# Will this change to a Trainium2 kernel pass its check?

The kernel runs 3 model parts in a row (stable3, qwenmoe, mobilellm) on the 8 cores of one Trainium2 chip. It is written with Tile and Bass and kept as a source tree under src/, which a build step joins into one file. The check builds it, runs it in the instruction-level simulator with the race detector on, and compares the outputs with a reference. The source before the change passes.

## The change

~~~diff
--- a/src/common/arena.py
+++ b/src/common/arena.py
@@ -3,13 +3,13 @@
 from src.common.kit import BF16, F32
 FIXED = {
     "tab32": ([128, WIDTH], F32), "tab16": ([128, WIDTH], BF16), "place": ([128, 4, 96], BF16), "minus_half": ([128, 12], F32),
-    "gain2": ([128, 16], F32), "gates": ([128, 4, 96], F32), "ga": ([128, 2], F32), "gm": ([128, 2], F32), "turn": ([128, 128], BF16),
+    "gain2": ([128, 16], F32), "gates": ([128, 4, 96], F32), "ga": ([128, 2], F32), "gm": ([128, 2], F32), "turn": ([128, 2, 2, 64], BF16),
     "stat": ([128, 64], F32),
     "x_all": ([96, 2560], BF16), "hid1": ([128, 7, 96], BF16), "y0": ([128, 512], BF16), "hid2": ([128, 12, 96], BF16),
     "y0_0": ([96, 512], BF16), "y0_1": ([96, 512], BF16), "y0_2": ([96, 512], BF16), "y0_3": ([96, 512], BF16), "part_o": ([96, 512], BF16),
     "got2": ([96, 896], BF16), "gots": ([96, 4, 144], BF16), "y1r": ([48, 2, 144], BF16), "got_o": ([96, 512], BF16), "y1b": ([64, 448], BF16), "y0r": ([32, 512], BF16),
     "qkv_tail": ([16, 1920], BF16), "xt": ([128, 2, 48], BF16), "xm": ([128, 2, 48], F32), "xg": ([128, 2, 48], BF16), "sq3": ([128, 2, 48], F32),
-    "p": ([128, 193], F32), "pb": ([128, 193], BF16), "pt": ([96, 2, 128], BF16), "dg": ([128, 120], BF16), "pn": ([6, 120], BF16),
+    "p": ([128, 194], F32), "pb": ([128, 4, 2, 48], BF16), "pt": ([96, 4, 128], BF16), "dg": ([128, 120], BF16), "pn": ([6, 120], BF16),
     "mt": ([64, 18, 6], BF16), "x2": ([128, 2, 48], F32), "sq4": ([128, 2, 48], F32),
     "pay": ([128, 2, 48], BF16), "ss_row": ([1, 48], F32), "rdiag": ([48, 48], F32), "r4": ([128, 48], F32), "gate4": ([128, 144], F32), "up4": ([128, 144], F32),
     "silu4": ([128, 144], F32), "hid4": ([128, 3, 48], BF16), "y2": ([48, 144], BF16),
@@ -20,7 +20,7 @@
 ZONES = {
     "low": {
         "z1": (0, [96, 2560], BF16), "ht1": (5120, [128, 20, 96], BF16), "silu1": (8960, [128, 672], F32), "part1": (11648, [96, 2048], BF16),
-        "kt": (0, [128, 18, 194], BF16), "sparse": (7008, [128, 18 * 38], BF16), "pq": (11840, [112, 962], BF16),
+        "kt": (0, [128, 36, 97], BF16), "even": (7008, [128, 36 * 32], BF16), "odd": (9312, [128, 36 * 32], BF16), "pq": (11840, [112, 962], BF16),
     },
     "high": {
         "turn_parts": (1408, [128, 2, 128], F32), "place32": (4480, [128, 4, 96], F32),
--- a/src/common/consts.py
+++ b/src/common/consts.py
@@ -1,5 +1,5 @@
 import numpy as np
-MAIN = {"ident": 128, "fold12": 32, "own6": 6}
+MAIN = {"ident": 128, "fold12": 32, "own6": 6, "parity": 2}
 SMALL = {"fold6": 32, "rows18": 128}
 MADE = {"ones": 128, "eighth": 96, "twice48": 48}
 AT, WIDTH = {}, 0
@@ -16,6 +16,7 @@
         "ident": p == q,
         "fold12": (p // 48 * 6 + p % 6 == q) & (p < 96),
         "own6": scored(p, q),
+        "parity": p % 32 // 3 % 2 == q,
         "fold6": p % 6 == q % 32,
         "rows18": scored(q, p % 6),
     }
--- a/src/common/vectors.py
+++ b/src/common/vectors.py
@@ -22,7 +22,7 @@
     nc, mem, pool = kit.nc, kit.mem, kit.lines["pool"]
     for ap in (kit.c32["ones"], kit.c16["ones"]):
         pool.inc(nc.gpsimd.memset(ap, 1.0))
-    for name in ("ga", "gm"):
+    for name in ("ga", "gm", "turn"):
         pool.inc(nc.gpsimd.memset(mem[name][:], 0.0))
     pool.wait(nc.gpsimd, pool.inc(nc.gpsimd.memset(mem["place32"][:], 0.0)))
     core = nc.gpsimd.partition_id()
@@ -60,7 +60,10 @@
             nc.vector.tensor_copy(out=mem[("ga", "gm")[c // 2]][:n, c % 2:c % 2 + 1], in_=bank[TURN][:n, 64 + c:65 + c])
         nc.vector.tensor_copy(out=mem["gain2"][:].rearrange("p (c j) -> p c j", j=4), in_=bank[TURN][:, 80:96].rearrange("p (j c) -> p c j", j=4))
         dve.wait(nc.vector, made)
-        dve.inc(nc.vector.tensor_tensor(out=mem["turn"][:], in0=parts[:, 0], in1=parts[:, 1], op=ALU.add))
+        for g in range(2):
+            own = slice(64 * g, 64 * g + 64)
+            twice = [parts[own, k, own].rearrange("p (o f) -> p o f", o=1).broadcast_to([64, 2, 64]) for k in range(2)]
+            dve.inc(nc.vector.tensor_tensor(out=mem["turn"][own, g], in0=twice[0], in1=twice[1], op=ALU.add))
         pe.wait(nc.scalar, third)
         act.inc(nc.scalar.copy(out=mem["gates"][:, 0:3, :].rearrange("p e t -> p (e t)"), in_=bank[GATES][:, 0:288]))
         lines["place"].wait(nc.scalar, lines["place"].total)
--- a/src/mobilellm/attend.py
+++ b/src/mobilellm/attend.py
@@ -1,30 +1,30 @@
 from src.common.evacuate import deal, ends
 from src.common.lines import section
 from src.mobilellm import queries, softmax
-from src.mobilellm.config import E, FLIP, MIX, PAIRS, PN, ROT, SCORES, SEQ, SS, V, row_of
+from src.mobilellm.config import E, FLIPS, MIX, PN, ROT, SCORES, SEQ, SLOTS, SS, V, row_of
 def mix(kit, shown):
     nc, mem, stream = kit.nc, kit.mem, kit.stream
     v = stream.wait(nc.tensor, "mo_v0")
-    shown[0][0].wait(nc.tensor, shown[0][1])
     ps = mem.bank[MIX]
-    for i in range(PAIRS):
-        for g in range(2):
-            for s in range(2):
-                nc.tensor.matmul(ps[64 * g:64 * g + 64, 3 * i:3 * i + 3], lhsT=v[:, 2 * i + g, E * s:E * s + E],
-                                 rhs=mem["pt"][:, s, row_of(i) + 3 * g:row_of(i) + 3 * g + 3], start=i == 0 and s == 0, stop=False,
-                                 skip_group_check=True, tile_position=(0, 64 * g))
-    shown[1][0].wait(nc.tensor, shown[1][1])
-    pn = mem["pn"][:, 0:108].rearrange("c (b g h) -> c g b h", b=SEQ, g=6)
-    cols = ps[:, 0:54].rearrange("p (b m h) -> p m b h", b=SEQ, m=3)
+    for x in range(SLOTS):
+        if x % 2 == 0:
+            shown[x // 2][0].wait(nc.tensor, shown[x // 2][1])
+        for c, m, d in ((c, m, d) for c in range(3) for m in range(3) for d in range(2)):
+            i, at = 3 * (2 * c + d) + m, 18 * c + 6 * m
+            nc.tensor.matmul(ps[64 * d:64 * d + 64, at:at + 6], lhsT=v[:, i, E * x:E * x + E], rhs=mem["pt"][:, x, row_of(i):row_of(i) + 6],
+                             start=x == at == 0, stop=False, skip_group_check=True, tile_position=(0, 64 * d))
+    shown[2][0].wait(nc.tensor, shown[2][1])
+    pn = mem["pn"][:, 0:108].rearrange("q (c d n h) -> q d n c h", c=3, d=2, n=6)
+    cols = ps[:, 0:54].rearrange("p (c n h) -> p n c h", c=3, n=6)
     for n in range(6):
-        m, g = divmod(n, 2)
-        mm = nc.tensor.matmul(cols[64 * g:64 * g + 64, m], lhsT=mem["v_new"][:SEQ, E * n:E * n + E], rhs=pn[:, n], start=False, stop=n >= 4,
-                              skip_group_check=True, tile_position=(0, 64 * g))
+        for d in range(2):
+            mm = nc.tensor.matmul(cols[64 * d:64 * d + 64, n], lhsT=mem["v_new"][:SEQ, E * n:E * n + E], rhs=pn[:, d, n], start=False, stop=n == 5,
+                                  skip_group_check=True, tile_position=(0, 64 * d))
     stream.free(mm, "mo_v0")
-    cols = ps[:, 0:54].rearrange("p (b m h) -> p m h b", b=SEQ, m=3)
-    heads = mem["mt"][:].rearrange("p (m g h) b -> p m g h b", m=3, g=2)
+    cols = ps[:, 0:54].rearrange("p (c k) -> p k c", c=3)
+    heads = mem["mt"][:].rearrange("p k (c d) -> p d k c", c=3)
     done = (kit.lines["freed"], stream.count_of("mo_v0"))
-    return deal(kit, [(*done, heads[:, :, g], cols[64 * g:64 * g + 64]) for g in range(2)])
+    return deal(kit, [(*done, heads[:, d], cols[64 * d:64 * d + 64]) for d in range(2)])
 def run(kit):
     mem = kit.mem
     with section(kit, "mo_attend") as sec:
@@ -33,8 +33,8 @@
         queries.values(kit, tokens_rooted)
         kit.fill.take(5)
         shown = softmax.turn(kit, *softmax.probabilities(kit, scored, rooted))
-        names = ("gq", "stat", "v_new", "qt", "turn", "sparse", "kt", "p", "pb", "pt", "dg", "pn", "mt", "tab16", "tab32", "minus_half")
+        names = ("gq", "stat", "v_new", "qt", "turn", "even", "odd", "kt", "p", "pb", "pt", "dg", "pn", "mt", "tab16", "tab32", "minus_half")
         mixed = mix(kit, shown)
         kit.fill.ends(sec)
-        ends(sec, mixed, *(mem[t] for t in names), *(mem.bank[b] for b in {V, SS, FLIP, ROT, SCORES, MIX, PN}))
+        ends(sec, mixed, *(mem[t] for t in names), *(mem.bank[b] for b in {V, SS, *FLIPS, ROT, SCORES, MIX, PN}))
 
--- a/src/mobilellm/config.py
+++ b/src/mobilellm/config.py
@@ -4,7 +4,8 @@
 HEADS_ALL = GROUPS * HEADS
 PAIRS = SEQ * GROUPS // 2
 BAND = 5
-PITCH = 38
+PITCH = 32
+SLOTS = 4
 KEYS = 193
 NEW = 96
 TILES = 9
@@ -21,6 +22,7 @@
 KEY_FLIP = ((0, 1), (3, 4))
 KEY_PARTS = (10, 8)
 V, SS, FLIP, ROT, SCORES, MIX, PN = 1, 2, 4, 7, 0, 2, 1
+FLIPS = (4, 3)
 def both(ap):
     return ap[:, 0:128].rearrange("p (i t) -> p i t", i=2)[:, :, 0:48]
 def loads_project(ins):
@@ -32,12 +34,12 @@
         at += width
     return out
 def loads_past(ins, name):
-    src, out, first = ins[f"mobilellm_{name}_past"].rearrange("b g (p h) e -> p (b g) (h e)", h=2), [], 0
+    src, out, first = ins[f"mobilellm_{name}_past"][:, :, :, :].flatten().rearrange("(i p f) -> p i f", p=96, f=SLOTS * E), [], 0
     for n, pairs in enumerate(KEY_PARTS if name == "k" else (PAIRS,)):
-        step, rows = (pairs, 2 * pairs) if name == "k" else (pairs // 2, 2 * pairs)
-        out.append(Load(f"mo_{name}{n}", [96, rows, 128], lambda t, first=first, step=step, rows=rows:
-                        [(t[:, i:i + step], src[:, first + i:first + i + step]) for i in range(0, rows, step)]))
-        first += rows
+        step = pairs // 2
+        out.append(Load(f"mo_{name}{n}", [96, pairs, SLOTS * E], lambda t, first=first, step=step, pairs=pairs:
+                        [(t[:, i:i + step], src[:, first + i:first + i + step]) for i in range(0, pairs, step)]))
+        first += pairs
     return out
 def loads_out(ins):
     src = ins["mobilellm_w_o"].rearrange("(k p) n -> p k n", p=E)
--- a/src/mobilellm/keys.py
+++ b/src/mobilellm/keys.py
@@ -12,18 +12,17 @@
             m = min(BANK, count - first)
             ps = mem.bank[KEY_FLIP[part][n]][:].bitcast(BF16)
             for i in range(first, first + m):
-                for half in range(2):
-                    at = 192 * (i - first) + 96 * half
-                    for g in range(2):
-                        op = nc.tensor.transpose(ps[64 * g:64 * g + 64, at:at + 96], raw[:, 2 * i + g, E * half:E * half + E],
-                                                 kit.c16["ident"][:96, 0:96], tile_position=(0, 64 * g))
+                for t in range(2):
+                    at = 192 * (i - first) + 96 * t
+                    op = nc.tensor.transpose(ps[:, at:at + 96], raw[:, i, 2 * E * t:2 * E * t + 2 * E], kit.c16["ident"][:96, 0:96])
             if first + m == count:
                 stream.free(op, load)
                 done = (kit.lines["freed"], stream.count_of(load))
             else:
                 done = (pe, pe.inc(op))
-            src = ps[:, 0:192 * m].rearrange("p (i h s) -> p i h s", i=m, h=2)
-            dst = mem["kt"][:, begin + first:begin + first + m, 0:2 * (NEW + 1)].rearrange("p i (h s) -> p i h s", h=2)[:, :, :, 0:NEW]
-            shown += deal(kit, [(*done, dst, src)], ("dve", "act")[n])
+            src = ps[:, 0:192 * m].rearrange("p (i t g s) -> p g i t s", i=m, t=2, g=2)
+            at = slice(begin + first, begin + first + m)
+            dst = mem["kt"][:].rearrange("p (i g) c -> p g i c", g=2)[:, :, at, 0:NEW].rearrange("p g i (t s) -> p g i t s", t=2)
+            shown += deal(kit, [(*done, dst[:, g], src[:, g]) for g in range(2)], ("dve", "act")[n])
         ends(sec, shown, mem["kt"], mem["tab16"], *(mem.bank[b] for b in KEY_FLIP[part]))
 
--- a/src/mobilellm/queries.py
+++ b/src/mobilellm/queries.py
@@ -36,16 +36,20 @@
 def rotate(kit, turned):
     nc, mem, pe, dve = kit.nc, kit.mem, kit.lines["pe"], kit.lines["dve"]
     dve.wait(nc.tensor, turned)
-    rotated = pe.inc(nc.tensor.matmul(mem.bank[ROT][:, 0:72], lhsT=mem["turn"][:], rhs=mem["qt"][:].rearrange("p j c b -> p (j c b)"),
-                                      start=True, stop=True))
+    for g in range(2):
+        mm = nc.tensor.matmul(mem.bank[ROT][:, 72 * g:72 * g + 72], lhsT=mem["turn"][:, g].rearrange("p d e -> p (d e)"),
+                              rhs=mem["qt"][:].rearrange("p j c b -> p (j c b)"), start=True, stop=True)
+    rotated = pe.inc(mm)
     summed = sums(kit)
-    rot = mem.bank[ROT][:, 0:72].rearrange("p (j c b) -> p j c b", j=3, c=4)
+    rot = mem.bank[ROT][:, 0:144].rearrange("p (g j c b) -> p g j c b", g=2, j=3, c=4)
     shown = []
-    for g, name in enumerate(("dve", "act")):
-        rows = slice(64 * g, 64 * g + 64)
-        sparse = mem["sparse"][rows].rearrange("p (b m w) -> p b m w", b=SEQ, m=3)[:, :, :, 3 * g:3 * g + 3]
-        new = mem["kt"][rows].rearrange("p (b m) s -> p b m s", b=SEQ)[:, :, :, NEW]
-        shown += deal(kit, [(pe, rotated, sparse, rot[rows, :, 0:3, :].rearrange("p h m b -> p b m h")),
-                            (pe, rotated, new, rot[rows, :, 3, :].rearrange("p m b -> p b m"))], name)
+    for half, (name, buffer) in enumerate((("dve", "even"), ("act", "odd"))):
+        rows = slice(64 * half, 64 * half + 64)
+        sparse = mem[buffer][rows].rearrange("p (b m g w) -> p g b m w", b=SEQ, m=3, g=2)
+        jobs = [(pe, rotated, sparse[:, g, :, :, 0:3], rot[rows, g, :, 0:3, :].rearrange("p h m b -> p b m h")) for g in range(2)]
+        if half == 0:
+            new = mem["kt"][rows].rearrange("p (b m g) s -> p g b m s", b=SEQ, m=3)[:, :, :, :, NEW]
+            jobs.append((pe, rotated, new, rot[rows, :, :, 3, :].rearrange("p g m b -> p g b m")))
+        shown += deal(kit, jobs, name)
     return shown, *scales(kit, summed)
 
--- a/src/mobilellm/softmax.py
+++ b/src/mobilellm/softmax.py
@@ -1,16 +1,18 @@
 from src.common.evacuate import deal
 from src.common.flip import flip
 from src.common.kit import ACT, ALU, AX
-from src.mobilellm.config import BAND, FLIP, KEYS, NEW, PAIRS, PITCH, PN, ROT, SCORES, SEQ
+from src.mobilellm.config import BAND, FLIPS, KEYS, NEW, PAIRS, PITCH, PN, SCORES, SEQ
 def scores(kit, ready):
     nc, mem = kit.nc, kit.mem
     for line, count in ready:
         line.wait(nc.tensor, count)
-    for r in range(BAND):
+    halves = (("even", 0, NEW + 1), ("odd", NEW + 1, NEW))
+    for r, g, half in ((r, g, half) for r in range(BAND) for g in range(2) for half in halves):
         for i in range(r, PAIRS, BAND):
-            a, first = i // BAND, PITCH * i - 6 * r
-            mm = nc.tensor.matmul(mem.bank[SCORES][32 * a:32 * a + 32, 0:KEYS], lhsT=mem["sparse"][:, first:first + 32], rhs=mem["kt"][:, i, 0:KEYS],
-                                  start=r == 0, stop=i + BAND >= PAIRS or r == BAND - 1, skip_group_check=True, tile_position=(0, 32 * a))
+            a, first, (name, at, width) = i // BAND, PITCH * (2 * i + g) - 6 * r - 3 * g, half
+            mm = nc.tensor.matmul(mem.bank[SCORES][32 * a:32 * a + 32, at:at + width], lhsT=mem[name][:, first:first + 32],
+                                  rhs=mem["kt"][:, 2 * i + g, 0:width], start=r == g == at, stop=g == 1 and (i + BAND >= PAIRS or r == BAND - 1),
+                                  skip_group_check=True, tile_position=(0, 32 * a))
     return kit.lines["pe"].inc(mm)
 def compact(ap):
     return ap.rearrange("p (a w) -> p a w", a=4)[:, :, 0:6 * BAND]
@@ -24,24 +26,32 @@
     dve.wait(nc.vector, dve.inc(nc.vector.reduce_max(out=st[:, 49:50], in_=sc[:, 0:KEYS], axis=AX.X)))
     low = dve.inc(nc.vector.tensor_scalar(out=st[:, 50:51], in0=st[:, 49:50], scalar1=st[:, 48:49], scalar2=-1.0, op0=ALU.mult, op1=ALU.mult))
     dve.wait(nc.scalar, low)
-    raised = act.inc(nc.scalar.activation(out=p[:], in_=sc[:, 0:KEYS], func=ACT.Exp, bias=st[:, 50:51], scale=st[:, 48:49],
+    raised = act.inc(nc.scalar.activation(out=p[:, 0:KEYS], in_=sc[:, 0:KEYS], func=ACT.Exp, bias=st[:, 50:51], scale=st[:, 48:49],
                                           accum_out=st[:, 51:52]))
     act.wait(nc.vector, raised)
     dve.wait(nc.vector, dve.inc(nc.vector.reciprocal(out=st[:, 52:53], in_=st[:, 51:52])))
-    scaled = dve.inc(nc.vector.tensor_scalar(out=mem["pb"][:], in0=p[:], scalar1=st[:, 52:53], scalar2=None, op0=ALU.mult))
+    shares = dve.inc(nc.vector.tensor_scalar(out=st[:, 53:55], in0=kit.c32["parity"], scalar1=st[:, 52:53], scalar2=None, op0=ALU.mult))
+    past = p[:].rearrange("p (s w) -> p s w", s=2)[:, :, 0:NEW].rearrange("p s (t q) -> p t s q", t=2)
+    own = mem["pb"][:].rearrange("p (t s) g q -> p g t s q", t=2)
+    dve.wait(nc.vector, shares)
+    dve.wait(nc.scalar, shares)
+    scaled = [(dve, dve.inc(nc.vector.tensor_scalar(out=own[:, 0], in0=past, scalar1=st[:, 53:54], scalar2=None, op0=ALU.mult))),
+              (act, act.inc(nc.scalar.activation(out=own[:, 1], in_=past, func=ACT.Copy, scale=st[:, 54:55])))]
     diag = dve.inc(nc.vector.tensor_scalar(out=mem["dg"][:].rearrange("p (a w) -> p a w", a=4), in0=compact(kit.c16["ident"]), scalar1=p[:, NEW:NEW + 1], scalar2=st[:, 52:53],
                                            op0=ALU.mult, op1=ALU.mult))
     return scaled, diag
 def turn(kit, scaled, diag):
     nc, mem, pe, dve = kit.nc, kit.mem, kit.lines["pe"], kit.lines["dve"]
-    dve.wait(nc.tensor, scaled)
-    op, ps = flip(kit, FLIP, [mem["pb"][:, (NEW + 1) * s:(NEW + 1) * s + 96] for s in range(2)], 128)
-    flipped = pe.inc(op)
+    for line, count in scaled:
+        line.wait(nc.tensor, count)
+    jobs = []
+    for n, b in enumerate(FLIPS):
+        op, ps = flip(kit, b, [mem["pb"][:, x].rearrange("p g q -> p (g q)") for x in (2 * n, 2 * n + 1)], 128)
+        jobs.append((pe, pe.inc(op), mem["pt"][:, 2 * n:2 * n + 2], ps[:96, 0:256].rearrange("p (s r) -> p s r", s=2)))
     dve.wait(nc.tensor, diag)
     spread = pe.inc(nc.tensor.matmul(mem.bank[PN][:SEQ, 0:120], lhsT=kit.c16["own6"], rhs=mem["dg"][:], start=True, stop=True))
     kit.fill.take(1)
-    shown = deal(kit, [(pe, flipped, mem["pt"][:], ps[:96, 0:256].rearrange("p (s r) -> p s r", s=2)),
-                       (pe, spread, mem["pn"][:], mem.bank[PN][:SEQ, 0:120])])
+    shown = deal(kit, [*jobs, (pe, spread, mem["pn"][:], mem.bank[PN][:SEQ, 0:120])])
     nc.scalar.preload_act_table(ACT.Silu)
     return shown
 
--- a/src/qwenmoe/layer.py
+++ b/src/qwenmoe/layer.py
@@ -2,12 +2,14 @@
 from src.common.evacuate import ends
 from src.common.lines import section
 from src.common.warm import warm
+from src.mobilellm.config import NEW
 from src.qwenmoe import down, experts, scale, tokens
 from src.qwenmoe.config import DOWN_A, DOWN_B, EXPERTS, ROWS, UP
 def run(kit, upto):
     nc, mem, lines, dve = kit.nc, kit.mem, kit.lines, kit.lines["dve"]
     with section(kit, "qwenmoe") as sec:
-        sec.ends(lines["pool"], lines["pool"].inc(nc.gpsimd.memset(mem["sparse"][:], 0.0)), mem["sparse"])
+        for name, ap in (("even", mem["even"][:]), ("odd", mem["odd"][:]), ("kt", mem["kt"][:, :, NEW])):
+            sec.ends(lines["pool"], lines["pool"].inc(nc.gpsimd.memset(ap, 0.0)), mem[name])
         kit.stream.issue(upto)
         down.seed_a(kit, 0)
         warm(kit, DOWN_B[1], 28)
--- a/src/stable3/layer.py
+++ b/src/stable3/layer.py
@@ -37,6 +37,6 @@
         for name in ("rows", "gates_in", "qkv_tail"):
             sec.ends(lines["small"], lines["small"].total, mem[name])
         sec.ends(lines["place"], lines["place"].total, mem["place32"])
-        for name in ("tab16", "tab32", "place32", "ga", "gm"):
+        for name in ("tab16", "tab32", "place32", "ga", "gm", "turn"):
             sec.ends(pool, pool.total, mem[name])
 
~~~

## Review

The change re-lays the MobileLLM keys, scores and probabilities and moves zone buffers. Where is each fixed tile and zone placed, and which tiles share bytes in src/common/arena.py?

~~~text
$ cat -n src/common/arena.py | sed -n '1,80p'
1	from contextlib import ExitStack
2	from src.common.consts import WIDTH
3	from src.common.kit import BF16, F32
4	FIXED = {
5	    "tab32": ([128, WIDTH], F32), "tab16": ([128, WIDTH], BF16), "place": ([128, 4, 96], BF16), "minus_half": ([128, 12], F32),
6	    "gain2": ([128, 16], F32), "gates": ([128, 4, 96], F32), "ga": ([128, 2], F32), "gm": ([128, 2], F32), "turn": ([128, 128], BF16),
7	    "stat": ([128, 64], F32),
8	    "x_all": ([96, 2560], BF16), "hid1": ([128, 7, 96], BF16), "y0": ([128, 512], BF16), "hid2": ([128, 12, 96], BF16),
9	    "y0_0": ([96, 512], BF16), "y0_1": ([96, 512], BF16), "y0_2": ([96, 512], BF16), "y0_3": ([96, 512], BF16), "part_o": ([96, 512], BF16),
10	    "got2": ([96, 896], BF16), "gots": ([96, 4, 144], BF16), "y1r": ([48, 2, 144], BF16), "got_o": ([96, 512], BF16), "y1b": ([64, 448], BF16), "y0r": ([32, 512], BF16),
11	    "qkv_tail": ([16, 1920], BF16), "xt": ([128, 2, 48], BF16), "xm": ([128, 2, 48], F32), "xg": ([128, 2, 48], BF16), "sq3": ([128, 2, 48], F32),
12	    "p": ([128, 193], F32), "pb": ([128, 193], BF16), "pt": ([96, 2, 128], BF16), "dg": ([128, 120], BF16), "pn": ([6, 120], BF16),
13	    "mt": ([64, 18, 6], BF16), "x2": ([128, 2, 48], F32), "sq4": ([128, 2, 48], F32),
14	    "pay": ([128, 2, 48], BF16), "ss_row": ([1, 48], F32), "rdiag": ([48, 48], F32), "r4": ([128, 48], F32), "gate4": ([128, 144], F32), "up4": ([128, 144], F32),
15	    "silu4": ([128, 144], F32), "hid4": ([128, 3, 48], BF16), "y2": ([48, 144], BF16),
16	    "gotf": ([96, 4, 144], BF16), "gq": ([48, 1922], BF16), "mt_all": ([64, 8, 108], BF16), "ss_all": ([8, 48], F32), "h4a": ([128, 8, 48], BF16),
17	    "h4b": ([128, 48], BF16), "got4": ([96, 4, 144], BF16),
18	    "out0b": ([96, 512], BF16), "out1": ([96, 1152], BF16), "out1b": ([96, 896], BF16), "out2": ([48, 1152], BF16),
19	}
20	ZONES = {
21	    "low": {
22	        "z1": (0, [96, 2560], BF16), "ht1": (5120, [128, 20, 96], BF16), "silu1": (8960, [128, 672], F32), "part1": (11648, [96, 2048], BF16),
23	        "kt": (0, [128, 18, 194], BF16), "sparse": (7008, [128, 18 * 38], BF16), "pq": (11840, [112, 962], BF16),
24	    },
25	    "high": {
26	        "turn_parts": (1408, [128, 2, 128], F32), "place32": (4480, [128, 4, 96], F32),
27	        "silu2": (0, [128, 2, 288], F32), "tmp2": (2304, [128, 288], F32), "gs2": (3456, [128, 288], F32), "rdiag2": (4608, [96, 96], F32),
28	    },
29	    "rows": {
30	        "vec_in": (0, [10, 512], BF16), "rows": (2560, [4, 864], BF16), "gates_in": (4288, [96, 3], BF16), "vec1f": (4320, [128, 2, 20], F32),
31	        "v_new": (768, [32, 384], BF16), "qt": (1536, [128, 3, 4, 6], BF16),
32	    },
33	    "parts": {
34	        "got1": (0, [96, 2048], BF16), "sq2": (0, [96, 2048], BF16),
35	        "part_a0": (0, [112, 576], BF16), "part_a1": (1152, [112, 576], BF16), "part_b": (2304, [96, 896], BF16),
36	    },
37	    "tokens": {"ht2": (0, [128, 16, 96], BF16), "part4": (768, [112, 576], BF16)},
38	}
39	RING = 118 * 1024
40	def size_of(shape, dtype):
41	    n = 4 if dtype == F32 else 2
42	    for d in shape[1:]:
43	        n *= d
44	    return -(-n // 32) * 32
45	class Arena:
46	    def __init__(self, nc):
47	        self.nc, self.stack, self.t = nc, ExitStack(), {}
48	        self.start = -(-nc.sbuf_base // 32) * 32
49	        at = 0
50	        for name, (shape, dtype) in FIXED.items():
51	            self.put(name, shape, dtype, at)
52	            at += size_of(shape, dtype)
53	        for uses in ZONES.values():
54	            for name, (offset, shape, dtype) in uses.items():
55	                self.put(name, shape, dtype, at + offset)
56	            at += max(offset + size_of(shape, dtype) for offset, shape, dtype in uses.values())
57	        self.ring_at = at
58	        self.total = at + RING
59	        self.fence = self.stack.enter_context(nc.sbuf_tensor("arena", [128, self.total // 2], BF16))
60	        self.bank = [self.stack.enter_context(nc.psum_tensor(f"bank{i}", [128, 512], F32)) for i in range(8)]
61	    def put(self, name, shape, dtype, at):
62	        self.t[name] = self.nc.alloc_sbuf_tensor_at(name, shape, dtype, offset=self.start + at)
63	        return self.t[name]
64	    def __getitem__(self, name):
65	        return self.t[name]
~~~

Placement: the new even tile takes bytes 7008 to 9312 and odd 9312 to 11616 of zone low, so both now overlap silu1 (8960 to 11648); the old sparse ended at 8376. Hazards: memset of even or odd against silu1; space for larger pb, pt, turn; turn's memset. Which lines in src write, read or end silu1, ht1, z1, part1, sparse, kt, pq and turn_parts?

~~~text
$ grep -rnE 'silu1|ht1|"z1"|part1"|sparse|"kt"|"pq"|turn_parts|"turn"' src
src/qwenmoe/layer.py:10:        sec.ends(lines["pool"], lines["pool"].inc(nc.gpsimd.memset(mem["sparse"][:], 0.0)), mem["sparse"])
src/stable3/down.py:20:    return deal(kit, [(line, count, mem["part1"][:, 512 * n:512 * n + 512], mem.bank[DOWN[n]][:96, :]) for n, (line, count) in enumerate(done)],
src/stable3/norm.py:38:    x, z, st, ht, vec = mem["x_all"], mem["z1"], mem["stat"], mem["ht1"], mem["vec1f"]
src/stable3/layer.py:33:            for name in ("x_all", "stat", "z1", "ht1", "silu1", "hid1", "part1", "tab16", "tab32", "vec_in", "vec1f", "minus_half"):
src/stable3/gate_up.py:20:                    mm = across(kit, [places[m] for m in ms], cols, mem["ht1"][:, J * c + j, :], c == j == 0, J * c + j == TILES - 1)
src/stable3/gate_up.py:33:    s, hid, out = mem["silu1"], mem["hid1"], []
src/mobilellm/queries.py:39:    rotated = pe.inc(nc.tensor.matmul(mem.bank[ROT][:, 0:72], lhsT=mem["turn"][:], rhs=mem["qt"][:].rearrange("p j c b -> p (j c b)"),
src/mobilellm/queries.py:46:        sparse = mem["sparse"][rows].rearrange("p (b m w) -> p b m w", b=SEQ, m=3)[:, :, :, 3 * g:3 * g + 3]
src/mobilellm/queries.py:47:        new = mem["kt"][rows].rearrange("p (b m) s -> p b m s", b=SEQ)[:, :, :, NEW]
src/mobilellm/queries.py:48:        shown += deal(kit, [(pe, rotated, sparse, rot[rows, :, 0:3, :].rearrange("p h m b -> p b m h")),
src/mobilellm/project.py:48:    pq = mem["pq"]
src/mobilellm/project.py:57:        ends(sec, shown, *(mem[t] for t in ("gotf", "xg", "sq3", "pq", "ga", "qkv_tail", "tab16", "tab32")),
src/mobilellm/attend.py:36:        names = ("gq", "stat", "v_new", "qt", "turn", "sparse", "kt", "p", "pb", "pt", "dg", "pn", "mt", "tab16", "tab32", "minus_half")
src/mobilellm/softmax.py:12:            mm = nc.tensor.matmul(mem.bank[SCORES][32 * a:32 * a + 32, 0:KEYS], lhsT=mem["sparse"][:, first:first + 32], rhs=mem["kt"][:, i, 0:KEYS],
src/mobilellm/keys.py:26:            dst = mem["kt"][:, begin + first:begin + first + m, 0:2 * (NEW + 1)].rearrange("p i (h s) -> p i h s", h=2)[:, :, :, 0:NEW]
src/mobilellm/keys.py:28:        ends(sec, shown, mem["kt"], mem["tab16"], *(mem.bank[b] for b in KEY_FLIP[part]))
src/schedule.py:41:    x.at("y0 parts").rows_to_owners((mem["got1"][:], mem["part1"][:]))
src/schedule.py:54:    x.at("qkv parts").sequences_to_owners(mem["gq"], mem["pq"])
src/common/arena.py:6:    "gain2": ([128, 16], F32), "gates": ([128, 4, 96], F32), "ga": ([128, 2], F32), "gm": ([128, 2], F32), "turn": ([128, 128], BF16),
src/common/arena.py:22:        "z1": (0, [96, 2560], BF16), "ht1": (5120, [128, 20, 96], BF16), "silu1": (8960, [128, 672], F32), "part1": (11648, [96, 2048], BF16),
src/common/arena.py:23:        "kt": (0, [128, 18, 194], BF16), "sparse": (7008, [128, 18 * 38], BF16), "pq": (11840, [112, 962], BF16),
src/common/arena.py:26:        "turn_parts": (1408, [128, 2, 128], F32), "place32": (4480, [128, 4, 96], F32),
src/common/vectors.py:49:        parts, ident = mem["turn_parts"], kit.c32["ident"]
src/common/vectors.py:63:        dve.inc(nc.vector.tensor_tensor(out=mem["turn"][:], in0=parts[:, 0], in1=parts[:, 1], op=ALU.add))
src/common/vectors.py:69:            for name in ("rows", "gates_in", "gain2", "turn", "turn_parts", "ga", "gm", "gates", "place", "place32", "tab16", "tab32"):
~~~

Continuing on the zone low overlap: which section order does src/schedule.py set, in particular qwenmoe, exchanges, keys and attention?

~~~text
$ cat -n src/schedule.py | sed -n '1,80p'
1	from concourse.engine_type import EngineType
2	from src.common import consts, outputs, vectors
3	from src.common.arena import Arena
4	from src.common.exchange import Exchange, mine_pieces, row_pieces
5	from src.common.kit import Kit
6	from src.common.lines import Line, section
7	from src.common.stream import Stream
8	from src.mobilellm import attend, finish, keys, mlp, out, project
9	from src.mobilellm import config as mobilellm_config
10	from src.mobilellm.config import MINE
11	from src.qwenmoe import config as qwenmoe_config
12	from src.qwenmoe import head
13	from src.qwenmoe import layer as qwenmoe
14	from src.qwenmoe.fill import Fill
15	from src.stable3 import config as stable3_config
16	from src.stable3 import layer as stable3
17	from src.stable3 import rest as stable3_rest
18	def loads(ins):
19	    keys = mobilellm_config.loads_past(ins, "k")
20	    into, a, b = qwenmoe_config.loads_in(ins), qwenmoe_config.loads_down(ins, "a"), qwenmoe_config.loads_down(ins, "b")
21	    return (stable3_config.loads(ins) + into[:12] + a[:2] + into[12:] + a[2:]
22	            + mobilellm_config.loads_project(ins) + b[:1] + keys + mobilellm_config.loads_past(ins, "v")
23	            + mobilellm_config.loads_out(ins) + b[1:] + stable3_rest.loads(ins) + mobilellm_config.loads_mlp(ins))
24	def frees(names):
25	    first = [n for n in names if n.startswith("st_") and n != "st_rest" or n.startswith(("qw_gate", "qw_up"))]
26	    return first + ["qw_down_a0", "qw_down_a1", "qw_down_a2", "qw_down_a3", "qw_down_a3t", "mo_qkv", "mo_k0", "mo_k1", "qw_down_b0", "mo_v0",
27	                    "qw_down_b1", "qw_down_b2", "qw_down_b3", "mo_o", "st_rest", "mo_gate", "mo_up", "mo_down"]
28	def run(tc, ins, outs):
29	    kit = Kit(tc, ins, outs)
30	    mem = kit.mem = Arena(kit.nc)
31	    kit.lines = {name: Line(tc, name) for name in ("xin", "vin", "small", "place", "pe", "act", "dve", "pool")}
32	    with mem.stack, tc.manual_schedule(engines={EngineType.Pool, EngineType.SP}), Exchange(kit) as x:
33	        stream = loads(ins)
34	        kit.stream = Stream(kit, stream, frees([ld.name for ld in stream]))
35	        consts.embed(kit)
36	        first_layer(kit, mem, x)
37	        second_layer(kit, mem, x)
38	        third_layer(kit, mem, x)
39	def first_layer(kit, mem, x):
40	    stable3.run(kit, "qw_up31")
41	    x.at("y0 parts").rows_to_owners((mem["got1"][:], mem["part1"][:]))
42	def second_layer(kit, mem, x):
43	    vectors.spread(kit)
44	    head.run(kit)
45	    x.at("y0").owned_to_all([mem[name] for name in qwenmoe_config.ROWS], mem["y0"], 512)
46	    qwenmoe.run(kit, "mo_o")
47	    x.at("y1 parts").halves_to_owners(mem["gotf"], mem["part_a0"], hold=True)
48	def third_layer(kit, mem, x):
49	    nc, outs = kit.nc, kit.outs
50	    kit.fill = Fill(kit)
51	    qwenmoe.second_half(kit)
52	    filled(kit, "y1", 0, warm=(2, 11))
53	    project.run(kit, "mo_down")
54	    x.at("qkv parts").sequences_to_owners(mem["gq"], mem["pq"])
55	    x.at("second parts").halves_to_owners(mem["gots"], mem["part_a1"])
56	    keys.run(kit, 0)
57	    keys.run(kit, 1)
58	    attend.run(kit)
59	    x.at("mix").slots_to_all(mem["mt_all"], mem["mt"])
60	    filled(kit, "mix", 19, "b")
61	    outputs.mine(kit, "y1r", ("gotf", "gots"), 1)
62	    out.run(kit)
63	    x.at("h4").mine_to_all(mem["h4a"], mem["h4b"], mem["pay"])
64	    x.at("h4 sums").row_to_all(mem["ss_all"], mem["ss_row"])
65	    x.at("early rows").to_rank0([p for h in range(2) for p in mine_pieces(mem["out1"][48 * h:48 * h + 48], mem["y1r"][:, h, :], MINE)])
66	    filled(kit, "h4", 8, "o", warm=(2, 12))
67	    x.at("rest parts").rows_to_owners((mem["got2"][:], mem["part_b"][:]), (mem["got_o"][:], mem["part_o"][:]))
68	    mlp.run(kit)
69	    x.at("mlp parts").halves_to_owners(mem["got4"], mem["part4"])
70	    for rows in (slice(0, 48), slice(48, 96)):
71	        nc.sync.dma_start(out=outs[1][rows, 0:1152], in_=mem["out1"][rows])
72	    for n, name in enumerate(qwenmoe_config.ROWS):
73	        nc.sync.dma_start(out=outs[0][:, 512 * n:512 * n + 512], in_=mem[name][:])
74	    outputs.rows(kit, "y1b", "got2", 0, 2, 448, 6, "dve")
75	    outputs.rows(kit, "y0r", "got_o", 0, 1, 512, 7, "act")
76	    filled(kit, "parts", 0, warm=(1, 5))
77	    x.at("rest rows").to_rank0(row_pieces(mem["out1b"], mem["y1b"], 2, 448) + row_pieces(mem["out0b"], mem["y0r"], 1, 512))
78	    finish.run(kit)
79	    x.at("y2 rows").to_rank0(mine_pieces(mem["out2"], mem["y2"], MINE))
80	    nc.sync.dma_start(out=outs[1][:, 1152:], in_=mem["out1b"][:])
~~~

Schedule order: stable3, vectors, qwenmoe, then project, keys twice and attend. In src/stable3/layer.py, what do lines 15 to 45 list as ended, and on which counts, for silu1 and place tiles?

~~~text
$ cat -n src/stable3/layer.py | sed -n '1,45p'
1	from src.common import vectors
2	from src.common.consts import MAIN_W
3	from src.common.lines import section
4	from src.stable3 import down, gate_up, norm
5	from src.stable3.config import CHUNKS
6	def run(kit, upto):
7	    nc, mem, lines = kit.nc, kit.mem, kit.lines
8	    with section(kit, "stable3") as sec:
9	        kit.x_ready = lines["xin"].inc(nc.sync.dma_start(out=mem["x_all"][:], in_=kit.ins["stable3_x"][:, :]), 16)
10	        kit.stream.issue("st_gate0")
11	        lines["vin"].inc(nc.sync.dma_start(out=mem["tab32"][:, 0:MAIN_W], in_=kit.tables[0][:, :]), 16)
12	        for i, name in enumerate(("stable3_g_m", "stable3_b_m")):
13	            src = kit.ins[name].rearrange("(c f) -> c f", c=CHUNKS)
14	            lines["vin"].inc(nc.scalar.dma_start(out=mem["vec_in"][CHUNKS * i:CHUNKS * i + CHUNKS, :], in_=src), 16)
15	        pool = lines["pool"]
16	        pool.wait(nc.gpsimd, pool.inc(nc.gpsimd.memset(mem["minus_half"][:], -0.5)))
17	        kit.stream.issue("st_down4")
18	        vectors.load(kit)
19	        std = norm.stats(kit)
20	        vectors.made(kit)
21	        for name in ("out0b", "out1", "out1b", "out2"):
22	            sec.ends(pool, pool.inc(nc.gpsimd.memset(mem[name][:], 0.0)), mem[name])
23	        vec = norm.gains(kit)
24	        ready = norm.features(kit, std, vec)
25	        up_done = gate_up.matmuls(kit, ready)
26	        down.seed(kit)
27	        hid = gate_up.hidden(kit, up_done)
28	        done = down.matmuls(kit, hid)
29	        down.store(kit, done)
30	        norm.small_tables(kit)
31	        kit.stream.issue(upto)
32	        for line in (lines["act"], lines["dve"]):
33	            for name in ("x_all", "stat", "z1", "ht1", "silu1", "hid1", "part1", "tab16", "tab32", "vec_in", "vec1f", "minus_half"):
34	                sec.ends(line, line.total, mem[name])
35	            for b in range(8):
36	                sec.ends(line, line.total, mem.bank[b])
37	        for name in ("rows", "gates_in", "qkv_tail"):
38	            sec.ends(lines["small"], lines["small"].total, mem[name])
39	        sec.ends(lines["place"], lines["place"].total, mem["place32"])
40	        for name in ("tab16", "tab32", "place32", "ga", "gm"):
41	            sec.ends(pool, pool.total, mem[name])
~~~

vectors.made zeroes turn on pool, and src/stable3/layer.py line 40 lists it ended in the patch. Which banks does the fill work in attend use, against new FLIPS bank 3?

~~~text
$ cat -n src/qwenmoe/fill.py | sed -n '1,70p'
1	from src.common.evacuate import deal
2	from src.common.products import along
3	from src.common.warm import warm
4	from src.qwenmoe import down
5	from src.qwenmoe.config import A, B, DOWN_B, EXPERTS, HID
6	from src.stable3 import rest as stable3_rest
7	ORDER = ("qw_down_b0", "qw_down_b1", "qw_down_b2", "qw_down_b3", "st_rest")
8	class Fill:
9	    def __init__(self, kit):
10	        self.kit, self.steps, self.done, self.shown, self.touched = kit, [], {}, None, {}
11	        banks = [f"bank{b}" for b in DOWN_B]
12	        for what in ORDER:
13	            if what == "qw_down_b1":
14	                self.steps.append((("place", "y0", *banks), None, lambda: down.seed(kit)))
15	            if what == "st_rest":
16	                for i in range(8):
17	                    names = (f"bank{stable3_rest.BANK}", *(("hid1",) if i else ("x_all", "tab16")))
18	                    self.steps.append((names, what if i == 7 else None, lambda i=i: stable3_rest.step(kit, i)))
19	                continue
20	            e, blocks = int(what[-1]), range(len(B))
21	            order = [(m, i) for i in blocks for m in range(3)] if e == EXPERTS - 1 else [(m, i) for m in range(3) for i in blocks]
22	            for n, (m, i) in enumerate(order):
23	                self.steps.append((("hid2", banks[i]), what if n == len(order) - 1 else None, lambda e=e, m=m, i=i: self.product(e, m, i)))
24	    def product(self, e, m, i):
25	        kit, (first, width) = self.kit, B[i]
26	        w = kit.stream.wait(kit.nc.tensor, f"qw_down_b{e}")
27	        [mm] = along(kit, [kit.mem.bank[DOWN_B[i]][:96, 0:width]], kit.mem["hid2"][:HID[m], 3 * e + m, :],
28	                     [w[:HID[m], m, first - A:first - A + width]], e == m == 0, e == EXPERTS - 1 and m == 2)
29	        if e == EXPERTS - 1 and m == 2 and i == 0:
30	            self.done[0] = self.counted = (kit.lines["pe"], kit.lines["pe"].inc(mm))
31	        return mm
32	    def take(self, count):
33	        kit, names = self.kit, set()
34	        for touched, freed, step in self.steps[:count]:
35	            self.counted = None
36	            mm = step()
37	            names |= {*touched}
38	            if freed:
39	                kit.stream.free(mm, freed)
40	                done = {f"qw_down_b{EXPERTS - 1}": 1, "st_rest": 2}.get(freed)
41	                self.done[done] = (kit.lines["freed"], kit.stream.count_of(freed))
42	        steps, self.steps = self.steps[:count], self.steps[count:]
43	        if steps:
44	            self.shown = (kit.lines["freed"], kit.stream.count_of(freed)) if freed else self.counted or (kit.lines["pe"], kit.lines["pe"].inc(mm))
45	            self.touched |= dict.fromkeys(names, self.shown)
46	    def store(self, what):
47	        mem = self.kit.mem
48	        if what == "b":
49	            jobs = [(*self.done[i], mem["part_b"][:, a - A:a - A + width], mem.bank[b][:96, 0:width]) for i, ((a, width), b) in enumerate(zip(B, DOWN_B))]
50	            banks, shown = DOWN_B, deal(self.kit, jobs, "act dve")
51	        else:
52	            banks, shown = (stable3_rest.BANK,), deal(self.kit, [(*self.done[2], mem["part_o"][:], mem.bank[stable3_rest.BANK][:96, :])], "act")
53	        for b, at in zip(banks, shown):
54	            self.touched[f"bank{b}", at[0]] = self.touched[f"part_{what}", at[0]] = at
55	    def warm(self, bank, count):
56	        at = (self.kit.lines["pe"], self.kit.lines["pe"].inc(warm(self.kit, bank, count)))
57	        self.touched |= dict.fromkeys((f"bank{bank}", "x_all", "tab16"), at)
58	    def ends(self, sec):
59	        for name, (line, count) in self.touched.items():
60	            name = name[0] if isinstance(name, tuple) else name
61	            sec.ends(line, count, self.kit.mem.bank[int(name[4:])] if name.startswith("bank") else self.kit.mem[name])
62	        self.touched = {}
~~~

Fill work names DOWN_B and stable3_rest.BANK. What does deal return per job and which engine takes each, and what does ends require?

~~~text
$ cat -n src/common/evacuate.py | sed -n '1,60p'
1	def deal(kit, jobs, order="dve act"):
2	    nc = kit.nc
3	    engines = {"dve": (nc.vector, nc.vector.tensor_copy), "act": (nc.scalar, nc.scalar.copy)}
4	    names, out = order.split(), []
5	    for i, (line, count, dst, src) in enumerate(jobs):
6	        name = names[i % len(names)]
7	        eng, copy = engines[name]
8	        line.wait(eng, count)
9	        out.append((kit.lines[name], kit.lines[name].inc(copy(out=dst, in_=src))))
10	    return out
11	def ends(sec, shown, *tensors):
12	    last = {}
13	    for line, count in shown:
14	        last[line] = max(count, last.get(line, 0))
15	    for line, count in last.items():
16	        for t in tensors:
17	            sec.ends(line, count, t)
~~~

With its default order, deal alternates dve and act and returns one entry per job. In src/mobilellm/softmax.py, which engine last touches stat columns 48 to 55 and p, before and between the changed lines?

~~~text
$ cat -n src/mobilellm/softmax.py | sed -n '1,50p'
1	from src.common.evacuate import deal
2	from src.common.flip import flip
3	from src.common.kit import ACT, ALU, AX
4	from src.mobilellm.config import BAND, FLIP, KEYS, NEW, PAIRS, PITCH, PN, ROT, SCORES, SEQ
5	def scores(kit, ready):
6	    nc, mem = kit.nc, kit.mem
7	    for line, count in ready:
8	        line.wait(nc.tensor, count)
9	    for r in range(BAND):
10	        for i in range(r, PAIRS, BAND):
11	            a, first = i // BAND, PITCH * i - 6 * r
12	            mm = nc.tensor.matmul(mem.bank[SCORES][32 * a:32 * a + 32, 0:KEYS], lhsT=mem["sparse"][:, first:first + 32], rhs=mem["kt"][:, i, 0:KEYS],
13	                                  start=r == 0, stop=i + BAND >= PAIRS or r == BAND - 1, skip_group_check=True, tile_position=(0, 32 * a))
14	    return kit.lines["pe"].inc(mm)
15	def compact(ap):
16	    return ap.rearrange("p (a w) -> p a w", a=4)[:, :, 0:6 * BAND]
17	def probabilities(kit, scored, rooted):
18	    nc, mem, act, dve = kit.nc, kit.mem, kit.lines["act"], kit.lines["dve"]
19	    st, p, sc = mem["stat"], mem["p"], mem.bank[SCORES]
20	    kit.lines["pe"].wait(nc.vector, scored)
21	    kit.lines["pool"].wait(nc.vector, rooted)
22	    dve.wait(nc.vector, dve.inc(nc.vector.tensor_scalar(out=sc[:, NEW:NEW + 1], in0=sc[:, NEW:NEW + 1], scalar1=st[:, 47:48], scalar2=None,
23	                                                        op0=ALU.mult)))
24	    dve.wait(nc.vector, dve.inc(nc.vector.reduce_max(out=st[:, 49:50], in_=sc[:, 0:KEYS], axis=AX.X)))
25	    low = dve.inc(nc.vector.tensor_scalar(out=st[:, 50:51], in0=st[:, 49:50], scalar1=st[:, 48:49], scalar2=-1.0, op0=ALU.mult, op1=ALU.mult))
26	    dve.wait(nc.scalar, low)
27	    raised = act.inc(nc.scalar.activation(out=p[:], in_=sc[:, 0:KEYS], func=ACT.Exp, bias=st[:, 50:51], scale=st[:, 48:49],
28	                                          accum_out=st[:, 51:52]))
29	    act.wait(nc.vector, raised)
30	    dve.wait(nc.vector, dve.inc(nc.vector.reciprocal(out=st[:, 52:53], in_=st[:, 51:52])))
31	    scaled = dve.inc(nc.vector.tensor_scalar(out=mem["pb"][:], in0=p[:], scalar1=st[:, 52:53], scalar2=None, op0=ALU.mult))
32	    diag = dve.inc(nc.vector.tensor_scalar(out=mem["dg"][:].rearrange("p (a w) -> p a w", a=4), in0=compact(kit.c16["ident"]), scalar1=p[:, NEW:NEW + 1], scalar2=st[:, 52:53],
33	                                           op0=ALU.mult, op1=ALU.mult))
34	    return scaled, diag
35	def turn(kit, scaled, diag):
36	    nc, mem, pe, dve = kit.nc, kit.mem, kit.lines["pe"], kit.lines["dve"]
37	    dve.wait(nc.tensor, scaled)
38	    op, ps = flip(kit, FLIP, [mem["pb"][:, (NEW + 1) * s:(NEW + 1) * s + 96] for s in range(2)], 128)
39	    flipped = pe.inc(op)
40	    dve.wait(nc.tensor, diag)
41	    spread = pe.inc(nc.tensor.matmul(mem.bank[PN][:SEQ, 0:120], lhsT=kit.c16["own6"], rhs=mem["dg"][:], start=True, stop=True))
42	    kit.fill.take(1)
43	    shown = deal(kit, [(pe, flipped, mem["pt"][:], ps[:96, 0:256].rearrange("p (s r) -> p s r", s=2)),
44	                       (pe, spread, mem["pn"][:], mem.bank[PN][:SEQ, 0:120])])
45	    nc.scalar.preload_act_table(ACT.Silu)
46	    return shown
~~~

pb and mt are interleaved between dve and act. Back to the fill work: which banks are DOWN_B and BANK?

~~~text
$ grep -rnE '^(DOWN_B|DOWN_A|BANK|B|A|UP|DOWN) ?=|DOWN_B|BANK\b' src
src/qwenmoe/down.py:3:from src.qwenmoe.config import B, DOWN_A, DOWN_B, EXPERTS, HID
src/qwenmoe/down.py:42:    for bank, (first, width) in zip(DOWN_B, B):
src/qwenmoe/config.py:15:A = 1152
src/qwenmoe/config.py:16:B = [(1152, 448), (1600, 448)]
src/qwenmoe/config.py:17:DOWN_A, DOWN_B = ((4, 5), (6, 7)), (5, 6)
src/qwenmoe/layer.py:6:from src.qwenmoe.config import DOWN_A, DOWN_B, EXPERTS, ROWS, UP
src/qwenmoe/layer.py:13:        warm(kit, DOWN_B[1], 28)
src/qwenmoe/fill.py:5:from src.qwenmoe.config import A, B, DOWN_B, EXPERTS, HID
src/qwenmoe/fill.py:11:        banks = [f"bank{b}" for b in DOWN_B]
src/qwenmoe/fill.py:17:                    names = (f"bank{stable3_rest.BANK}", *(("hid1",) if i else ("x_all", "tab16")))
src/qwenmoe/fill.py:27:        [mm] = along(kit, [kit.mem.bank[DOWN_B[i]][:96, 0:width]], kit.mem["hid2"][:HID[m], 3 * e + m, :],
src/qwenmoe/fill.py:49:            jobs = [(*self.done[i], mem["part_b"][:, a - A:a - A + width], mem.bank[b][:96, 0:width]) for i, ((a, width), b) in enumerate(zip(B, DOWN_B))]
src/qwenmoe/fill.py:50:            banks, shown = DOWN_B, deal(self.kit, jobs, "act dve")
src/qwenmoe/fill.py:52:            banks, shown = (stable3_rest.BANK,), deal(self.kit, [(*self.done[2], mem["part_o"][:], mem.bank[stable3_rest.BANK][:96, :])], "act")
src/stable3/config.py:10:DOWN = (4, 5, 6, 7)
src/stable3/rest.py:4:BANK = 7
src/stable3/rest.py:10:    mem, ps = kit.mem, kit.mem.bank[BANK][:96, :]
src/mobilellm/keys.py:5:BANK = 5
src/mobilellm/keys.py:11:        for n, first in enumerate(range(0, count, BANK)):
src/mobilellm/keys.py:12:            m = min(BANK, count - first)
~~~

DOWN_B is banks 5 and 6 and rest BANK 7, so bank 3 is free of fill work. What do docs say of start, stop and the pending zero region in PSUM, which decides the first odd scores with start False?

~~~text
$ grep -rnE 'start=|start flag|zero region|pending|accumulat.*(bank|group)|skip_group_check' docs
(library or docs, not printed)
~~~

docs/trainium-docs/memories/02-psum.md lines 105 to 170 give start per bank and quadrant. Which lib lines decide whether interleaved SBUF writes of dve and act, as for pb and mt, overlap for the race detector?

~~~text
$ grep -rnE '[Rr]ace.*(byte|stride|interleav|overlap|exact)|(byte|stride|interleav|exact).*[Rr]ace' lib/concourse
(library or docs, not printed)
~~~

At lib/concourse/memory_access_tracker.pyi line 21, are interleaved accesses kept as exact bytes or as one enclosing span?

~~~text
$ cat -n lib/concourse/memory_access_tracker.pyi | sed -n '1,75p'
(library or docs, not printed)
~~~

memory_access_tracker.pyi lines 20 to 45 describe an on-chip footprint as partitions by bytes, each with strides and shapes; that the interleaved pb and mt writes count as distinct is likely, but not stated there. Adding turn, pb and pt costs 256, 352 and 512 bytes. What sizes for SBUF or its base and top do lib files print?

~~~text
$ grep -rnE '(sbuf_top|sbuf_base)[a-z_]* *[:=]|SBUF.*(192|207|208|196608|212992)|(192|207|208|196608|212992).*SBUF|sbuf_partition_[a-z_]*(size|bytes)[a-z_]* *=' lib/concourse
(library or docs, not printed)
~~~

The last search did not show the SBUF limit, apart from a comment of 192 KiB in integration.py line 3940; the space for 1120 more bytes stays open. The order against silu1 and the interleaved writes rest on likely readings. Does the changed kernel pass the check?

## Verdict

1. The change splits keys four ways by position, keeps even and odd query buffers, and masks probabilities by group with parity. Row 6r+3g+h gives (row // 3) % 2 = g, so the mask agrees with v's partitions 48g+s.
2. Zone low: kt ends at 6984, even spans 7008 to 9312, odd 9312 to 11616, pq starts at 11840. The overlap with silu1 (8960 to 11648) lies between the stable3 and qwenmoe sections; both list their tiles as ended, so Tile likely orders them.
3. Score windows start at 32(2i+g)-6r-3g; the furthest back is 27 columns, into the previous block's zeros. Upper kt rows of column NEW are zeroed in qwenmoe.
4. PSUM: start clears bits per bank and quadrant, so odd scores and later mix columns first overwrite, then add. dve and act read different quadrants of ROT and MIX. Bank 3 is outside DOWN_B (5, 6) and rest BANK 7.
5. Waits: shares follows raised and reciprocal; the tensor engine waits for both pb halves; mix waits for each pt half and pn. Interleaved pb and mt writes have strided footprints, likely judged disjoint.
6. turn's memset is counted on pool and ended in stable3.
7. Heaviest risk, still open: turn, pb and pt add 256+352+512 = 1120 bytes against an SBUF limit not read. It likely fits.

Forecast: passes.

## The check

~~~text
tile_stack_stable3_qwenmoe_mobilellm.py: 41 modules, 1526 lines
Relative error of output 0 in the simulator: 3.066e-03
Relative error of output 1 in the simulator: 4.716e-03
Relative error of output 2 in the simulator: 6.191e-03
1 passed
~~~

## What the pass rests on

The check passed, with relative errors 3.066e-03, 4.716e-03 and 6.191e-03, so the bytes fitted. Of the buffer choices, FLIPS = (4, 3) lets the second pair of transposes run while the first pair is copied. With one bank for both pairs and the waits unchanged, does the run fail, and under which name?

FLIPS gives each pair of probability transposes its own PSUM bank. In softmax.turn the tensor engine issues both pairs without waiting for the copies into pt. The first copy, on dve, waits for the first pair alone; the second copy, on act, for the second pair. If both pairs use bank 4, the second pair overwrites columns 0 to 256 with nothing to order the dve copy that reads them after it. The kernel should fail with a data race.

~~~diff
--- a/src/mobilellm/config.py
+++ b/src/mobilellm/config.py
@@ -22,7 +22,7 @@
 KEY_FLIP = ((0, 1), (3, 4))
 KEY_PARTS = (10, 8)
 V, SS, FLIP, ROT, SCORES, MIX, PN = 1, 2, 4, 7, 0, 2, 1
-FLIPS = (4, 3)
+FLIPS = (4, 4)
 def both(ap):
     return ap[:, 0:128].rearrange("p (i t) -> p i t", i=2)[:, :, 0:48]
 def loads_project(ins):
~~~

The build should succeed. The simulated run should stop with a data race from the race detector, PsumBankConflict or RaceCondition, on bank4 in mo_attend, between the second tensor engine transposes and the vector engine's copy into pt.

~~~text
tile_stack_stable3_qwenmoe_mobilellm.py: 41 modules, 1526 lines
E   concourse.bass_interp.WorkerRaceCondition: Worker process crashed during simulation: 1 (exit code 1), 2 (exit code 1), 3 (exit code 1), 4 (exit code 1), 5 (exit code 1), 6 (exit code 1), 7 (exit code 1), 8 (exit code 1)
E   Worker 1 raised bass_rust.PsumBankConflict: PSUM bank conflict (core 0): DVE READ(bank4) and the earlier PE WRITE(bank4) both use PSUM bank 4, partitions 0-31, and nothing orders them: the earlier instruction is PE instruction #1063 and engine DVE is only synchronized with PE instructions through #1061. Two engines may not access one 2048-byte PSUM bank within the same 32-partition quadrant at the same time, reads included and whether or not their bytes overlap (here partitions 0-95 on PE and 0-95 on DVE): the bank is one single-ported RAM per partition and the hardware does not arbitrate. On trn2 the NEFF runs to completion and NRT reports TRAINIUM_NC_ERROR_TYPE_PSUM_COLLISION (NRT_EXEC_COMPLETED_WITH_ERR, code 1004), a colliding read can return corrupted data and a colliding Activation or DVE write is mostly dropped; measured for every pairing of a PE write, an Activation read or write and a DVE read or write in one block, clean across quadrants and across banks. Order the two with a semaphore wait, or put them on different banks. (neuron-cc's scheduler fences such pairs, in a 
E   Prior Instruction I-2238 :  PE Matmult out=[dt.bfloat16@bank4_set+128:[[1024, 96], [1, 128]]] in=[dt.bfloat16@timed_kernel/tab16_95_set:[[600, 128], [1, 128]], dt.bfloat16@timed_kernel/pb_125_set+288:[[384, 128], [1, 96]]] start_tensor_calc=True stop_tensor_calc=True is_transpose=True tile_size=(128, 128) tile_position=(0, 0)  update:S[pe]++1 layer=timed_kernel
E   Current Instruction I-2243 : DVE TensorCopy wait:S[pe]>=40 out=[dt.bfloat16@timed_kernel/pt_126_set:[[512, 96], [1, 256]]] in=[dt.bfloat16@bank4_set:[[1024, 96], [1, 256]]]  update:S[dve]++1 layer=timed_kernel
E   Prior WRITE AP: PhysicalAccessPattern(ap=[[1024, 96], [1, 128]], offset=128, dtype=dt.bfloat16, dynamic_ap_info=None, memref='bank4', memsetref='bank4_set', shape_register=None, bass_ap=None)
E   Current READ AP: PhysicalAccessPattern(ap=[[1024, 96], [1, 256]], offset=0, dtype=dt.bfloat16, dynamic_ap_info=None, memref='bank4', memsetref='bank4_set', shape_register=None, bass_ap=None)
E   Prior Instruction Traceback:
E     File "test_sim_stack_stable3_qwenmoe_mobilellm.py", line 1161, in test_tile_stack_stable3_qwenmoe_mobilellm
E       _rtest()
E     File "test_sim_stack_stable3_qwenmoe_mobilellm.py", line 867, in test_tile_stack_stable3_qwenmoe_mobilellm
E       _ret = tile_stack_stable3_qwenmoe_mobilellm_kernel(tc, ins, outs)
E     File "src/main.py:6, in tile_stack_stable3_qwenmoe_mobilellm_kernel
E       schedule__run(tc, ins, outs)
E     File "src/schedule.py:38, in schedule__run
E       schedule__third_layer(kit, mem, x)
E     File "src/schedule.py:58, in schedule__third_layer
E       mobilellm_attend__run(kit)
E     File "src/mobilellm/attend.py:35, in mobilellm_attend__run
E       shown = mobilellm_softmax__turn(kit, *mobilellm_softmax__probabilities(kit, scored, rooted))
E     File "src/mobilellm/softmax.py:49, in mobilellm_softmax__turn
E       op, ps = common_flip__flip(kit, b, [mem["pb"][:, x].rearrange("p g q -> p (g q)") for x in (2 * n, 2 * n + 1)], 128)
E     File "src/common/flip.py:8, in common_flip__flip
E       op = kit.nc.tensor.transpose(ps[:cols, at:at + width], view, kit.c16["ident"][:rows, 0:width])
E   Current Instruction Traceback:
E     File "test_sim_stack_stable3_qwenmoe_mobilellm.py", line 1161, in test_tile_stack_stable3_qwenmoe_mobilellm
E       _rtest()
E     File "test_sim_stack_stable3_qwenmoe_mobilellm.py", line 867, in test_tile_stack_stable3_qwenmoe_mobilellm
E       _ret = tile_stack_stable3_qwenmoe_mobilellm_kernel(tc, ins, outs)
E     File "src/main.py:6, in tile_stack_stable3_qwenmoe_mobilellm_kernel
E       schedule__run(tc, ins, outs)
E     File "src/schedule.py:38, in schedule__run
E       schedule__third_layer(kit, mem, x)
E     File "src/schedule.py:58, in schedule__third_layer
E       mobilellm_attend__run(kit)
E     File "src/mobilellm/attend.py:35, in mobilellm_attend__run
E       shown = mobilellm_softmax__turn(kit, *mobilellm_softmax__probabilities(kit, scored, rooted))
E     File "src/mobilellm/softmax.py:54, in mobilellm_softmax__turn
E       shown = common_evacuate__deal(kit, [*jobs, (pe, spread, mem["pn"][:], mem.bank[mobilellm_config__PN][:mobilellm_config__SEQ, 0:120])])
E     File "src/common/evacuate.py:9, in common_evacuate__deal
E       out.append((kit.lines[name], kit.lines[name].inc(copy(out=dst, in_=src))))
E   (The other workers' errors are in this exception's `raised`, and on stderr.)
1 failed
~~~

## Why

In src/mobilellm/softmax.py, turn issues two pairs of transposes of pb, and each copy into pt waits on the pe semaphore for its own pair. FLIPS = (4, 3) in src/mobilellm/config.py puts the pairs in separate PSUM banks, and that version passed. With FLIPS = (4, 4) and the waits unchanged, worker 1 raised PsumBankConflict: the dve copy waited for S[pe] >= 40, and nothing ordered it after a second-pair transpose into bank 4. That bears out the bank choice alone; the parity mask, the memsets and the fit of the arena were not isolated. In these runs, the kernel passed where each copy into pt waited for the last transpose of pb into its bank, and failed where a later one lay beyond the wait.

Read before the verdict: src/common/arena.py:1-80, src/schedule.py:1-80, src/stable3/layer.py:1-45, src/qwenmoe/fill.py:1-70, src/common/evacuate.py:1-60, src/mobilellm/softmax.py:1-50, lib/concourse/memory_access_tracker.pyi:1-75.
